# Will this change to a Trainium2 kernel pass its check?

The kernel runs 3 model parts in a row (aimv2, helium, llama1b) on the 8 cores of one Trainium2 chip. It is written with Tile and Bass and kept as a source tree under src/, which a build step joins into one file. The check builds it, runs it in the instruction-level simulator with the race detector on, and compares the outputs with a reference. The source before the change passes.

## The change

~~~diff
--- a/src/aimv2/plan.py
+++ b/src/aimv2/plan.py
@@ -60,7 +60,7 @@
         self.lay(WEIGHTS, arena.WEIGHTS1, arena.WEIGHTS1_END)
         self.lay(SOFTMAX, arena.SOFTMAX1, arena.HEADS1)
         self.lay(HEADS, arena.HEADS1, arena.HIDDEN1)
-        self.lay(WORK, self.lay(ROWS, arena.HIDDEN1, arena.WORK3), arena.WORK3)
-        self.lay(DOWN, arena.WORK3, arena.WORK3_END)
+        self.lay(WORK, self.lay(ROWS, arena.HIDDEN1, arena.DOWN1), arena.DOWN1)
+        self.lay(DOWN, arena.DOWN1, arena.WORK1_END)
         self.receive_end = self.receive(RECEIVE, arena.RECEIVE, arena.RECEIVE_END)
 
--- a/src/common/arena.py
+++ b/src/common/arena.py
@@ -1,5 +1,5 @@
 from src.common.types import BF16, F32, P
-SLAB = 206 * 1024
+SLAB = 207 * 1024
 BANKS = 8
 K = 1024
 ENTRY, ENTRY_KEYS, ENTRY_END = 0, 16 * K, 24 * K
@@ -8,7 +8,7 @@
 SOFTMAX1 = WORK1
 HEADS1 = WORK1 + 8 * K
 HIDDEN1 = WORK1 + 12 * K
-WORK3, WORK3_END = WORK1_END - 11 * K, WORK1_END
+DOWN1 = WORK1_END - 11 * K
 WEIGHTS2, WEIGHTS2_END = 88 * K, 112 * K
 TWIN2, TWIN2_END = WEIGHTS2 + 8 * K, WEIGHTS2 + 16 * K
 WORK2, WORK2_END = 112 * K, 132 * K
--- a/src/llama1b/plan.py
+++ b/src/llama1b/plan.py
@@ -10,12 +10,14 @@
 FRONT_A = {"wqkv0": ([P, FIRST, COLUMNS], BF16)}
 FRONT_B = {"wqkv1": ([P, KT - FIRST, COLUMNS], BF16)}
 BACK = {"wo": ([P, KT, OUT], BF16)}
-EARLY = {"cosn": ([SEQS, 32], BF16), "sinn": ([SEQS, 32], BF16), "xs": ([P, 2, SEQS], BF16)}
-WORK = {
+EARLY = {
+    "cosn": ([SEQS, 32], BF16),
+    "sinn": ([SEQS, 32], BF16),
+    "xs": ([P, 2, SEQS], BF16),
+}
+FRONT = {
     "cosf": ([SEQS, 2, 32], F32),
     "sinf": ([SEQS, 2, 32], F32),
-    "sq": ([P, KT, SEQS], BF16),
-    "xg": ([P, KT, SEQS], BF16),
     "raw": ([SEQS, COLUMNS], F32),
     "turnA": ([SEQS, HEADS + 1, HEAD], F32),
     "turnB": ([SEQS, HEADS + 1, HEAD], F32),
@@ -23,6 +25,10 @@
     "spread": ([P, PAIRS * (ROWS + 8)], BF16),
     "knew": ([P, SEQS], BF16),
     "vnew": ([SEQS, HEAD], BF16),
+}
+TAIL = {
+    "sq": ([P, KT, SEQS], BF16),
+    "xg": ([P, KT, SEQS], BF16),
     "weights": ([ROWS, PAST + SEQS], BF16),
     "weightsT": ([P, TILES, ROWS], BF16),
     "ownT": ([SEQS, ROWS], BF16),
@@ -45,8 +51,8 @@
         self.lay(FRONT_B, arena.WEIGHTS1, arena.WEIGHTS1 + 6 * arena.K)
         self.lay(BACK, arena.RECEIVE, arena.RECEIVE + 8 * arena.K)
         self.lay(EARLY, work_at, arena.WORK2_END)
-        self.lay(WORK, arena.WORK3, arena.WORK3_END)
-        self.receive_end = self.receive(RECEIVE, receive_at, arena.RECEIVE_END)
+        self.lay(FRONT, arena.HIDDEN1, arena.HIDDEN1 + 7 * arena.K)
+        self.lay(TAIL, self.receive(RECEIVE, receive_at, arena.RECEIVE_END), arena.SLAB)
     def w_tile(self, i):
         return self.wqkv[0][:, i, :] if i < FIRST else self.wqkv[1][:, i - FIRST, :]
 
--- a/src/schedule.py
+++ b/src/schedule.py
@@ -103,20 +103,21 @@
         *front(0)[1:], (a_fold.run, a, 2), (a_fold.send, a, 2), (act, a, t0), *rotate(0), (turn, a, t3), (warm, 2, 1),
         (scores, b, 0, 0), (scores, b, 0, 1), (warm, 2, 2), (weights, b, 0, 0), (warm, 2, 1), (weights, b, 0, 1), (turn, a, t0), (warm, 2, 2), *mix(0),
         (down, a, t3), (a_down.send, a, t3), *front(1), (warm, 2, 2),
-        (h_project.run, b, 0), (l_enter.pick, b, c), (l_enter.send, c), (down, a, t0), (a_down.send, a, t0),
+        (h_project.run, b, 0), (l_enter.pick, b, c), (l_enter.send, c),
         (a_fold.run, a, t3), (a_fold.send, a, t3), *rotate(1), keys[0], (scores, b, 1, 0), (scores, b, 1, 1), keys[1],
-        (a_fold.rows, a, 1), (a_fold.rows, a, 2), (warm, 2, 2),
+        (a_fold.rows, a, 1), (a_fold.rows, a, 2),
         (l_enter.gain, c), (l_loads.load_cache, c, "v", [c.xg]), (l_loads.load_back, c, [c.xg]), (l_qkv.products, c, 0), (l_enter.sums, c), (l_enter.roots, c), (l_qkv.products, c, 1),
         (l_outputs.send_rows, a, 1, 2), (l_outputs.send_y1, b, 0),
         (weights, b, 1, 0), (weights, b, 1, 1), (l_qkv.tables, c), (l_qkv.rotate, c), *mix(1), *keys[2:], (a_fold.rows, a, 3),
         (l_outputs.store_y0, a, 1, 2), (l_outputs.store_y1, b, 0),
-        (l_scores.spread, c), *front(2)[:4], (l_scores.scores, c), *front(2)[4:], (a_fold.run, a, t0), (a_fold.rows, a, t0),
-        (l_scores.weights, c), (l_outputs.send_rows, a, 3, 0), (warm, 4, 3),
+        (l_scores.spread, c), *front(2)[:4], (l_scores.scores, c), *front(2)[4:], (l_scores.weights, c), (down, a, t0), (a_down.send, a, t0),
+        (l_outputs.send_rows, a, 3), (warm, 4, 1),
         (h_norm.tables, b, 2), (h_qkv.swap, b, 2), (h_qkv.values, b, 2), (l_mix.turn, c), (h_qkv.rotate, b, 2), (h_project.own_columns, a, b, 2),
-        (warm, 4, 2), (l_mix.values, c), (l_mix.lift, c), (l_mix.send, c), (l_outputs.store_y0, a, 3, 0),
-        (scores, b, 2, 0), (scores, b, 2, 1), (h_project.run, b, 1),
-        (l_outputs.send_y1, b, 1), (weights, b, 2, 0), (weights, b, 2, 1), (warm, 2, 1), *mix(2), (warm, 2, 4),
-        (l_project.run, b, c), (l_project.send, c), (warm, 2, 8), (h_project.run, b, 2), (l_outputs.send_last, b),
-        (l_outputs.store_y1, b, 1), (l_outputs.store_y2, c), (l_outputs.store_last, b),
+        (warm, 4, 2), (l_mix.values, c), (l_mix.lift, c), (l_mix.send, c),
+        (scores, b, 2, 0), (scores, b, 2, 1), (h_project.run, b, 1), (weights, b, 2, 0), (weights, b, 2, 1), (a_fold.run, a, t0), *mix(2),
+        (a_fold.rows, a, t0), (warm, 2, 2),
+        (l_project.run, b, c), (l_project.send, c), (l_outputs.send_y1, b, 1), (l_outputs.send_rows, a, 0),
+        (l_outputs.store_y0, a, 3), (warm, 2, 8), (h_project.run, b, 2), (l_outputs.send_last, b),
+        (l_outputs.store_y2, c), (l_outputs.store_y1, b, 1), (l_outputs.store_y0, a, 0), (l_outputs.store_last, b),
     ]
 
~~~

## Review

The diff moves llama1b tiles from WORK3 into a region at HIDDEN1 and a tail after RECEIVE, and raises SLAB to 207 K. Starting from the hunk in src/common/arena.py: what are the real offsets of WORK1, HIDDEN1, WORK1_END, RECEIVE and RECEIVE_END?

~~~text
$ cat -n src/common/arena.py | sed -n '1,75p'
1	from src.common.types import BF16, F32, P
2	SLAB = 206 * 1024
3	BANKS = 8
4	K = 1024
5	ENTRY, ENTRY_KEYS, ENTRY_END = 0, 16 * K, 24 * K
6	WEIGHTS1, WEIGHTS1_END = 24 * K, 49 * K
7	WORK1, WORK1_END = 49 * K, 88 * K
8	SOFTMAX1 = WORK1
9	HEADS1 = WORK1 + 8 * K
10	HIDDEN1 = WORK1 + 12 * K
11	WORK3, WORK3_END = WORK1_END - 11 * K, WORK1_END
12	WEIGHTS2, WEIGHTS2_END = 88 * K, 112 * K
13	TWIN2, TWIN2_END = WEIGHTS2 + 8 * K, WEIGHTS2 + 16 * K
14	WORK2, WORK2_END = 112 * K, 132 * K
15	CONSTS, CONSTS_END = 132 * K, 136 * K
16	RECEIVE, RECEIVE_END = 136 * K, 206 * K
17	assert RECEIVE_END <= SLAB
18	class Arena:
19	    def __init__(self, nc, stack):
20	        self.nc = nc
21	        self.slab = stack.enter_context(nc.sbuf_tensor("slab", [P, SLAB // 2], BF16))
22	        self.base = nc.sbuf_base - SLAB
23	        self.bank = [stack.enter_context(nc.psum_tensor(f"bank{i}", [P, 512], F32)) for i in range(BANKS)]
24	        self.used = {}
25	    def place(self, name, shape, dtype, at, end=SLAB):
26	        size = 2 if dtype == BF16 else 4
27	        for n in shape[1:]:
28	            size *= n
29	        assert at % 64 == 0 and at + size <= end, (name, at, size, end)
30	        tensor = self.nc.alloc_sbuf_tensor_at(name, list(shape), dtype, offset=self.base + at)
31	        self.used[name] = (at, at + size)
32	        return tensor, -(-(at + size) // 64) * 64
33	    def lay(self, places, at, end, prefix=""):
34	        out = {}
35	        for name, (shape, dtype) in places.items():
36	            out[name], at = self.place(prefix + name, shape, dtype, at, end)
37	        return out, at
38	def wide(bank):
39	    return bank.bitcast(BF16)
~~~

The lines give HIDDEN1 at 61 K, WORK3 and DOWN1 at 77 K, WORK1_END at 88 K, RECEIVE from 136 K to 206 K. From the hunks in src/llama1b/plan.py: which sizes do the moved tiles have, where does the receive area of this layer end, and does the tail fit below SLAB?

~~~text
$ cat -n src/llama1b/plan.py | sed -n '1,60p'
1	from src.common import arena
2	from src.common.places import Places
3	from src.common.types import BF16, CORES, F32, P
4	from src.llama1b.config import COLUMNS, FIRST, HEAD, HEADS, KT, OUT, PAIRS, PAST, ROWS, SEQS, TILES
5	CACHE = {
6	    "kc": ([P, SEQS, TILES, HEAD], BF16),
7	    "vc": ([P, SEQS, TILES, HEAD], BF16),
8	    "keysT": ([P, PAIRS, PAST], BF16),
9	}
10	FRONT_A = {"wqkv0": ([P, FIRST, COLUMNS], BF16)}
11	FRONT_B = {"wqkv1": ([P, KT - FIRST, COLUMNS], BF16)}
12	BACK = {"wo": ([P, KT, OUT], BF16)}
13	EARLY = {"cosn": ([SEQS, 32], BF16), "sinn": ([SEQS, 32], BF16), "xs": ([P, 2, SEQS], BF16)}
14	WORK = {
15	    "cosf": ([SEQS, 2, 32], F32),
16	    "sinf": ([SEQS, 2, 32], F32),
17	    "sq": ([P, KT, SEQS], BF16),
18	    "xg": ([P, KT, SEQS], BF16),
19	    "raw": ([SEQS, COLUMNS], F32),
20	    "turnA": ([SEQS, HEADS + 1, HEAD], F32),
21	    "turnB": ([SEQS, HEADS + 1, HEAD], F32),
22	    "turned": ([SEQS, HEADS + 1, HEAD], BF16),
23	    "spread": ([P, PAIRS * (ROWS + 8)], BF16),
24	    "knew": ([P, SEQS], BF16),
25	    "vnew": ([SEQS, HEAD], BF16),
26	    "weights": ([ROWS, PAST + SEQS], BF16),
27	    "weightsT": ([P, TILES, ROWS], BF16),
28	    "ownT": ([SEQS, ROWS], BF16),
29	    "mixT": ([HEAD, ROWS], BF16),
30	    "mixs": ([P, 2, SEQS], BF16),
31	    "ys": ([SEQS, OUT], BF16),
32	    "mean": ([SEQS, 1], F32),
33	    "r": ([SEQS, 1], F32),
34	    "nmax": ([ROWS, 3], F32),
35	    "rsum": ([ROWS, 3], F32),
36	    "rinv": ([ROWS, 1], F32),
37	}
38	RECEIVE = {"xR": ([P, CORES, 2, SEQS], BF16), "mixR": ([P, CORES, 2, SEQS], BF16), "yN": ([SEQS, CORES, OUT], BF16)}
39	class Plan(Places):
40	    def __init__(self, arena_, work_at, receive_at):
41	        super().__init__(arena_, "l_")
42	        self.at = {}
43	        self.lay(CACHE, arena.ENTRY, arena.ENTRY_END)
44	        self.lay(FRONT_A, arena.TWIN2, arena.TWIN2_END)
45	        self.lay(FRONT_B, arena.WEIGHTS1, arena.WEIGHTS1 + 6 * arena.K)
46	        self.lay(BACK, arena.RECEIVE, arena.RECEIVE + 8 * arena.K)
47	        self.lay(EARLY, work_at, arena.WORK2_END)
48	        self.lay(WORK, arena.WORK3, arena.WORK3_END)
49	        self.receive_end = self.receive(RECEIVE, receive_at, arena.RECEIVE_END)
50	    def w_tile(self, i):
51	        return self.wqkv[0][:, i, :] if i < FIRST else self.wqkv[1][:, i - FIRST, :]
~~~

The arena lines show HIDDEN1 at 61 K and DOWN1 at 77 K as neighbours inside WORK1. From the hunk in src/aimv2/plan.py: which tiles of that layer lie at HIDDEN1 and above, with which sizes, and where does its receive area end?

~~~text
$ cat -n src/aimv2/plan.py | sed -n '1,72p'
1	from src.aimv2.config import HIDDEN, KT, TILES, TOKENS
2	from src.common import arena
3	from src.common.places import Places, per
4	from src.common.types import BF16, CORES, F32, P
5	ENTRY = {
6	    **per(TILES, "x", [P, KT * P], BF16),
7	    **per(TILES, "h", [P, KT * P], BF16),
8	    "hT": ([P, KT, TOKENS], BF16),
9	}
10	SQUARES = per(TILES, "sq", [P, KT, P], BF16)
11	WEIGHTS = {
12	    "w1a": ([P, KT // 2, 3, P], BF16),
13	    "w1b": ([P, KT // 2, 3, P], BF16),
14	    "wo": ([P, KT, P], BF16),
15	    "wg": ([P, KT, HIDDEN], BF16),
16	    "wu": ([P, KT, HIDDEN], BF16),
17	    "wd": ([P, 3, KT * P], BF16),
18	}
19	SOFTMAX = {**per(TILES, "P", [P, TOKENS], BF16), **per(TILES, "PT", [P, TILES, P], BF16)}
20	HEADS = {
21	    "qT": ([P, TOKENS], BF16),
22	    "kT": ([P, TOKENS], BF16),
23	    "v": ([P, TILES, P], BF16),
24	}
25	ROWS = {
26	    **per(2, "tanh", [P, HIDDEN], F32),
27	    **per(2, "gate", [P, HIDDEN], F32),
28	    **per(2, "hid", [P, HIDDEN], BF16),
29	}
30	WORK = {
31	    "xs": ([P, TILES, P], BF16),
32	    **per(TILES, "mixs", [P, P], BF16),
33	    **per(TILES, "x1f", [P, P], F32),
34	    **per(TILES, "x1s", [P, P], BF16),
35	    **per(TILES, "ys", [P, P], BF16),
36	    **per(TILES, "yn", [P, P], BF16),
37	    **per(TILES // 2, "ssq", [P, 2], F32),
38	    **per(TILES // 2, "r", [P, 2], F32),
39	    **per(TILES, "nmax", [P, 1], F32),
40	    **per(TILES, "rsum", [P, 1], F32),
41	    **per(TILES, "rinv", [P, 1], F32),
42	    **per(TILES, "mean", [P, 1], F32),
43	    **per(TILES, "rh", [P, 1], F32),
44	    **per(TILES, "c", [P, 1], F32),
45	}
46	DOWN = {**per(TILES, "dns", [P, KT, P], BF16), **per(TILES, "hidT", [P, 3, P], BF16)}
47	RECEIVE = {
48	    **per(TILES, "mixR", [P, CORES, P], BF16),
49	    **per(TILES, "x1R", [P, CORES, P], BF16),
50	    **per(TILES, "dnR", [P, CORES, P], BF16),
51	    **per(TILES - 1, "zR", [P, CORES, P], BF16),
52	    **per(TILES, "yN", [P, CORES, P], BF16),
53	}
54	class Plan(Places):
55	    def __init__(self, arena_):
56	        super().__init__(arena_, "a_")
57	        self.at = {}
58	        self.lay(ENTRY, arena.ENTRY, arena.ENTRY_END)
59	        self.lay(SQUARES, arena.ENTRY_KEYS, arena.ENTRY_END)
60	        self.lay(WEIGHTS, arena.WEIGHTS1, arena.WEIGHTS1_END)
61	        self.lay(SOFTMAX, arena.SOFTMAX1, arena.HEADS1)
62	        self.lay(HEADS, arena.HEADS1, arena.HIDDEN1)
63	        self.lay(WORK, self.lay(ROWS, arena.HIDDEN1, arena.WORK3), arena.WORK3)
64	        self.lay(DOWN, arena.WORK3, arena.WORK3_END)
65	        self.receive_end = self.receive(RECEIVE, arena.RECEIVE, arena.RECEIVE_END)
~~~

The lines show ROWS (tanh, gate, hid) from HIDDEN1 at 61 K, dns and hidT from 77 K; the diff of src/llama1b/plan.py places FRONT on HIDDEN1. The end of each receive area is not shown. Following these names: where over all of src are hid, hidT, dns, tanh and gate written and read?

~~~text
$ grep -rnE 'hidT|\.hid\b|\.dns|\.tanh|\.gate\b|dnR|receive_end|"hid|HIDDEN =|def rows' src
src/aimv2/config.py:1:TOKENS, WIDTH, HEAD, HIDDEN = 512, 1024, 128, 352
src/aimv2/plan.py:28:    **per(2, "hid", [P, HIDDEN], BF16),
src/aimv2/plan.py:46:DOWN = {**per(TILES, "dns", [P, KT, P], BF16), **per(TILES, "hidT", [P, 3, P], BF16)}
src/aimv2/plan.py:50:    **per(TILES, "dnR", [P, CORES, P], BF16),
src/aimv2/plan.py:65:        self.receive_end = self.receive(RECEIVE, arena.RECEIVE, arena.RECEIVE_END)
src/aimv2/fold.py:9:    n = k.pe.add(matmul.accumulate(nc, out, [(k.consts.ident[:], p.dnR[t][:, r, :]) for r in range(CORES)]))
src/aimv2/fold.py:10:    k.pe.over(p.dnR[t])
src/aimv2/fold.py:17:def rows(k, p, t):
src/aimv2/mlp_down.py:13:            pairs = [(p.wd[0:w, j, c : c + P], p.hidT[t][0:w, j, :]) for j, (_, w) in enumerate(HID)]
src/aimv2/mlp_down.py:17:        n = lane.add(copy(p.dns[t][:, 4 * g : 4 * g + 4, :], bank[:].rearrange("p (i c) -> p i c", i=4)))
src/aimv2/mlp_down.py:19:        lane.over(bank, p.dns[t])
src/aimv2/mlp_down.py:20:    k.pe.over(p.wd, p.hidT[t])
src/aimv2/mlp_down.py:22:    k.exchange.scatter(p.dnR[t][:], p.dns[t][:], "R p S c -> S p R c")
src/aimv2/mlp_up.py:61:    n = k.act.add(nc.scalar.activation(p.tanh[i][:], gate[:, 0:HIDDEN], ACT.Tanh, scale=p.rh[t][:]))
src/aimv2/mlp_up.py:63:    k.take(k.dve, ("gate", i), ("hid", i))
src/aimv2/mlp_up.py:65:    n = k.dve.add(nc.vector.scalar_tensor_tensor(p.gate[i][:], p.tanh[i][:], 1.0, gate[:, 0:HIDDEN], ALU.add, ALU.mult))
src/aimv2/mlp_up.py:67:    k.dve.over(gate, p.tanh[i])
src/aimv2/mlp_up.py:69:    n = k.dve.add(nc.vector.scalar_tensor_tensor(p.hid[i][:], up[:, 0:HIDDEN], p.c[t][:], p.gate[i][:], ALU.mult, ALU.mult))
src/aimv2/mlp_up.py:70:    p.at["hidden", t] = k.give(n, UP[t], ("gate", i))
src/aimv2/mlp_up.py:71:    k.dve.over(up, p.gate[i], p.c[t], p.hid[i])
src/aimv2/mlp_up.py:77:    k.pe.wait(p.at["hidden", t])
src/aimv2/mlp_up.py:78:    n = k.pe.add(matmul.turn_blocks(nc, out, p.hid[i], k.consts.ident, HID))
src/aimv2/mlp_up.py:79:    k.give(n, ("hid", i))
src/aimv2/mlp_up.py:80:    k.pe.over(p.hid[i])
src/aimv2/mlp_up.py:82:    k.act.add(nc.scalar.copy(p.hidT[t][:, 0:2, :], out[:, 0:2, :]))
src/aimv2/mlp_up.py:83:    p.at["turned", t] = k.give(k.act.add(nc.scalar.copy(p.hidT[t][0:96, 2, :], out[0:96, 2, :])), TURN[i])
src/aimv2/mlp_up.py:84:    k.act.over(bank, p.hidT[t])
src/schedule.py:36:        b = h_plan.Plan(k.arena, a.receive_end)
src/schedule.py:37:        c = l_plan.Plan(k.arena, b.work_end, b.receive_end)
src/llama1b/plan.py:49:        self.receive_end = self.receive(RECEIVE, receive_at, arena.RECEIVE_END)
src/helium/plan.py:44:        self.receive_end = self.receive(RECEIVE, receive_at, arena.RECEIVE_END)
~~~

The hunk in src/schedule.py moves down of t0 behind l_scores.weights, which uses the FRONT tiles' layer. From that hunk: what does the old sequence look like in full, and what are t0 and t3?

~~~text
$ cat -n src/schedule.py | sed -n '48,124p'
48	        (consts.first,),
49	        CUT,
50	        (warm, 7, 5), (gains.turn, 7, 1),
51	        CUT,
52	        (a_norm.squares, a, 0, act), (a_norm.squares, a, 1, dve), (a_norm.squares, a, 2, act), (a_norm.squares, a, 3, act),
53	        (a_norm.roots, a, 0, (0,)), (a_norm.scale, a, 0), (a_norm.roots, a, 2, (2, 3)),
54	        (warm, 7, 10), (a_norm.turn, a, 0), (a_norm.copy, a, 0, dve), (warm, 7, 1), (a_norm.turn, a, 1), (a_norm.copy, a, 1, act),
55	        (a_norm.scale, a, 2), (a_qkv.gains, a, dve, range(2)),
56	        (warm, 7, 3), (a_norm.turn, a, 2), (a_norm.copy, a, 2, act), (a_norm.turn, a, 3), (a_norm.copy, a, 3, dve), (warm, 7, 2),
57	        (a_loads.load_rest, a),
58	        (h_loads.load_front, b, 0, []),
59	        (a_qkv.gains, a, act, (2, 3)), (a_qkv.gains, a, dve, range(4, 8)),
60	        (a_qkv.products, a),
61	        (a_qkv.copies, a),
62	        CUT,
63	        (consts.rest,),
64	        CUT,
65	    ]
66	def aimv2(k, a, b, c):
67	    t1, t2, t3, t0 = 1, 2, 3, 0
68	    s, e, w, m, m_send = a_att.scores, a_att.exponents, a_att.weights, a_att.mix, a_att.send
69	    on_dve, on_act = (lambda t: (a_att.copy, a, t, k.dve)), (lambda t: (a_att.copy, a, t, k.act))
70	    o, o_send = a_project.run, a_project.send
71	    gain = lambda lane, w, tiles: (a_up.gains, a, lane, w, tiles)
72	    u, sums, roots, act, turn, down, sq = a_up.products, a_up.sums, a_up.roots, a_up.activate, a_up.turn, a_down.run, a_up.squares
73	    return [
74	        (s, a, t1), (s, a, t2), (s, a, t3), (s, a, t0), (e, a, t1), (e, a, t2), (warm, 4, 2), (w, a, t1), (e, a, t3), (warm, 5, 2),
75	        on_dve(t1), (m, a, t1), (m_send, a, t1), (w, a, t2), (warm, 6, 1), on_act(t2), (e, a, t0), (m, a, t2), (m_send, a, t2),
76	        (w, a, t3), (warm, 5, 2), on_dve(t3), (m, a, t3), (m_send, a, t3), (w, a, t0), (warm, 6, 1), on_act(t0),
77	        (warm, 4, 5), (o, a, t1), (o_send, a, t1), gain(k.dve, a.wg, range(3)), (m, a, t0), (m_send, a, t0), (o, a, t2), (o_send, a, t2),
78	        gain(k.dve, a.wg, range(3, 8)), gain(k.act, a.wu, range(2)), (o, a, t3), (o_send, a, t3),
79	        gain(k.dve, a.wu, range(4, 8)), gain(k.act, a.wu, range(2, 4)),
80	        CUT, (gains.turn, 7, 2), CUT, (warm, 4, 3),
81	        (sq, a, t1, k.dve), (h_loads.load_front, b, 1, [a.sq[1]]), (h_loads.load_back, b, [a.sq[1]]),
82	        (u, a, t1, 0), (sums, a, t1), (roots, a, t1), (u, a, t1, 1), (act, a, t1), (o, a, t0), (o_send, a, t0),
83	        (sq, a, t2, k.dve), (u, a, t2, 0), (sums, a, t2), (roots, a, t2), (turn, a, t1), (warm, 2, 1),
84	        (down, a, t1), (a_down.send, a, t1), (u, a, t2, 1), (act, a, t2), (sq, a, t3, k.act), (h_weights.add_up, b, (0, 1)),
85	        (u, a, t3, 0), (sums, a, t3), (roots, a, t3), (turn, a, t2), (down, a, t2), (a_down.send, a, t2),
86	        (a_fold.run, a, t1), (a_fold.send, a, t1), (h_weights.add_up, b, range(2, 8)),
87	        (u, a, t3, 1), (sq, a, t0, k.act), (h_weights.angles, b), (act, a, t3), (u, a, t0, 0), (sums, a, t0), (roots, a, t0), (u, a, t0, 1),
88	    ]
89	def helium(k, a, b, c):
90	    u, act, turn, down, sq, sums, roots = a_up.products, a_up.activate, a_up.turn, a_down.run, a_up.squares, a_up.sums, a_up.roots
91	    t0, t3 = 0, 3
92	    def rotate(t):
93	        return [(h_norm.tables, b, t), (h_qkv.swap, b, t), (h_qkv.values, b, t), (h_qkv.rotate, b, t), (h_project.own_columns, a, b, t)]
94	    def mix(t):
95	        return [(h_att.mix, b, t, 0), (h_att.mix, b, t, 1), (h_att.send, b, t)]
96	    def front(t):
97	        return [(h_norm.squares, a, b, t), (h_qkv.products, a, b, t, 0), (h_norm.sums, b, t), (h_norm.roots, b, t),
98	                (h_qkv.products, a, b, t, 1), (h_qkv.rounded, b, t)]
99	    scores, weights = h_att.scores, h_att.weights
100	    keys = l_cache.steps(k, c)
101	    return [
102	        *front(0)[:1], (l_loads.load_cache, c, "k", [b.sq[0]]), (l_loads.load_front, c, [b.sq[0]]),
103	        *front(0)[1:], (a_fold.run, a, 2), (a_fold.send, a, 2), (act, a, t0), *rotate(0), (turn, a, t3), (warm, 2, 1),
104	        (scores, b, 0, 0), (scores, b, 0, 1), (warm, 2, 2), (weights, b, 0, 0), (warm, 2, 1), (weights, b, 0, 1), (turn, a, t0), (warm, 2, 2), *mix(0),
105	        (down, a, t3), (a_down.send, a, t3), *front(1), (warm, 2, 2),
106	        (h_project.run, b, 0), (l_enter.pick, b, c), (l_enter.send, c), (down, a, t0), (a_down.send, a, t0),
107	        (a_fold.run, a, t3), (a_fold.send, a, t3), *rotate(1), keys[0], (scores, b, 1, 0), (scores, b, 1, 1), keys[1],
108	        (a_fold.rows, a, 1), (a_fold.rows, a, 2), (warm, 2, 2),
109	        (l_enter.gain, c), (l_loads.load_cache, c, "v", [c.xg]), (l_loads.load_back, c, [c.xg]), (l_qkv.products, c, 0), (l_enter.sums, c), (l_enter.roots, c), (l_qkv.products, c, 1),
110	        (l_outputs.send_rows, a, 1, 2), (l_outputs.send_y1, b, 0),
111	        (weights, b, 1, 0), (weights, b, 1, 1), (l_qkv.tables, c), (l_qkv.rotate, c), *mix(1), *keys[2:], (a_fold.rows, a, 3),
112	        (l_outputs.store_y0, a, 1, 2), (l_outputs.store_y1, b, 0),
113	        (l_scores.spread, c), *front(2)[:4], (l_scores.scores, c), *front(2)[4:], (a_fold.run, a, t0), (a_fold.rows, a, t0),
114	        (l_scores.weights, c), (l_outputs.send_rows, a, 3, 0), (warm, 4, 3),
115	        (h_norm.tables, b, 2), (h_qkv.swap, b, 2), (h_qkv.values, b, 2), (l_mix.turn, c), (h_qkv.rotate, b, 2), (h_project.own_columns, a, b, 2),
116	        (warm, 4, 2), (l_mix.values, c), (l_mix.lift, c), (l_mix.send, c), (l_outputs.store_y0, a, 3, 0),
117	        (scores, b, 2, 0), (scores, b, 2, 1), (h_project.run, b, 1),
118	        (l_outputs.send_y1, b, 1), (weights, b, 2, 0), (weights, b, 2, 1), (warm, 2, 1), *mix(2), (warm, 2, 4),
119	        (l_project.run, b, c), (l_project.send, c), (warm, 2, 8), (h_project.run, b, 2), (l_outputs.send_last, b),
120	        (l_outputs.store_y1, b, 1), (l_outputs.store_y2, c), (l_outputs.store_last, b),
121	    ]
~~~

Hid tiles are read by PE in turn at src/aimv2/mlp_up.py:78, both turns stand before front(1) in src/schedule.py, while down of t0 reads wd and hidT. From the b argument in src/schedule.py:36: what does src/helium/plan.py lay in WORK1, WEIGHTS1 and the receive area?

~~~text
$ cat -n src/helium/plan.py | sed -n '1,56p'
1	from src.common import arena
2	from src.common.places import Places, per
3	from src.common.types import BF16, CORES, F32, P
4	from src.helium.config import COLUMNS, HEADS, KT, OUT, OUT_KT, TILES
5	WEIGHTS = {
6	    "wqkv": ([P, KT, COLUMNS], BF16),
7	    "wtwin": ([P, KT, COLUMNS], BF16),
8	    "wo": ([P, OUT_KT, OUT], BF16),
9	}
10	WORK = {
11	    "cosn": ([P, TILES, 64], BF16),
12	    "sinn": ([P, TILES, 64], BF16),
13	    "cosf": ([P, TILES, 64, 2], F32),
14	    "sinf": ([P, TILES, 64, 2], F32),
15	    "qkT": ([P, HEADS + 1, TILES * P], BF16),
16	    "v": ([P, TILES, P], BF16),
17	    **per(TILES, "zown", [P, 2, P], BF16),
18	    **per(TILES, "table", [P, 2, P], F32),
19	    **per(TILES, "diag", [P, P], F32),
20	    **per(2, "qkb", [P, 3 * P], BF16),
21	    **per(TILES, "mixs", [P, HEADS, P], BF16),
22	    **per(TILES, "ys", [P, OUT], BF16),
23	    **per(TILES, "mean", [P, 1], F32),
24	    **per(TILES, "r", [P, 1], F32),
25	    **per(TILES * HEADS, "nmax", [P, 1], F32),
26	    **per(TILES * HEADS, "rsum", [P, 1], F32),
27	    **per(TILES * HEADS, "rinv", [P, 1], F32),
28	}
29	SOFTMAX = {**per(3, "P", [P, TILES * P], BF16), **per(3, "PT", [P, TILES, P], BF16)}
30	SQUARES = per(2, "sq", [P, KT, P], BF16)
31	ROTARY = {"turnA": ([P, 3, P], F32), "turnB": ([P, 3, P], F32)}
32	RECEIVE = {
33	    **per(TILES, "mixR", [P, CORES, HEADS, P], BF16),
34	    **per(TILES, "yN", [P, CORES, OUT], BF16),
35	}
36	class Plan(Places):
37	    def __init__(self, arena_, receive_at):
38	        super().__init__(arena_, "h_")
39	        self.at = {}
40	        self.lay(WEIGHTS, arena.WEIGHTS2, arena.WEIGHTS2_END)
41	        self.work_end = self.lay(WORK, arena.WORK2, arena.WORK2_END)
42	        self.lay(ROTARY, self.lay(SOFTMAX, arena.SOFTMAX1, arena.HEADS1), arena.HEADS1)
43	        self.lay(SQUARES, arena.HEADS1, arena.HIDDEN1)
44	        self.receive_end = self.receive(RECEIVE, receive_at, arena.RECEIVE_END)
~~~

The helium plan lists its shapes by constant. From the shapes in src/llama1b/plan.py: which values do COLUMNS, FIRST, HEADS, KT, PAIRS, PAST, ROWS, SEQS and TILES have over src?

~~~text
$ grep -rnE '^[A-Z0-9_, ]+ = [-0-9A-Z(P]|def (over|wait|take|give|add|free|after|receive|lay|scatter|gather|send|own)\b|sbuf_base' src
src/main.py:2:EIGHT = ("core_a", "core_b", "hbm")
src/aimv2/config.py:1:TOKENS, WIDTH, HEAD, HIDDEN = 512, 1024, 128, 352
src/aimv2/config.py:2:TILES = TOKENS // 128
src/aimv2/config.py:3:ORDER = (1, 2, 3, 0)
src/aimv2/config.py:4:KT = WIDTH // 128
src/aimv2/config.py:5:EPS = 1e-05
src/aimv2/config.py:6:SCALE = 0.088388348
src/aimv2/config.py:7:GAIN_A, GAIN_M = 0, 8
src/aimv2/config.py:8:HID = ((0, 128), (128, 128), (256, 96))
src/aimv2/config.py:9:STAT = 0
src/aimv2/project.py:17:def send(k, p, t):
src/aimv2/fold.py:4:BANK = (4, 2, 2, 2)
src/aimv2/fold.py:15:def send(k, p, t):
src/aimv2/attention.py:5:TURN = (4, 7)
src/aimv2/attention.py:6:MIX = (5, 6)
src/aimv2/attention.py:50:def send(k, p, t):
src/aimv2/mlp_down.py:4:BANKS = (2, 3)
src/aimv2/mlp_down.py:21:def send(k, p, t):
src/aimv2/mlp_up.py:5:GATE, UP = (6, 4, 6, 4), (7, 5, 7, 5)
src/aimv2/mlp_up.py:6:TURN = (0, 1)
src/aimv2/qkv.py:3:Q, K, V = 4, 5, 6
src/common/arena.py:2:SLAB = 206 * 1024
src/common/arena.py:3:BANKS = 8
src/common/arena.py:4:K = 1024
src/common/arena.py:5:ENTRY, ENTRY_KEYS, ENTRY_END = 0, 16 * K, 24 * K
src/common/arena.py:6:WEIGHTS1, WEIGHTS1_END = 24 * K, 49 * K
src/common/arena.py:7:WORK1, WORK1_END = 49 * K, 88 * K
src/common/arena.py:8:SOFTMAX1 = WORK1
src/common/arena.py:9:HEADS1 = WORK1 + 8 * K
src/common/arena.py:10:HIDDEN1 = WORK1 + 12 * K
src/common/arena.py:11:WORK3, WORK3_END = WORK1_END - 11 * K, WORK1_END
src/common/arena.py:12:WEIGHTS2, WEIGHTS2_END = 88 * K, 112 * K
src/common/arena.py:13:TWIN2, TWIN2_END = WEIGHTS2 + 8 * K, WEIGHTS2 + 16 * K
src/common/arena.py:14:WORK2, WORK2_END = 112 * K, 132 * K
src/common/arena.py:15:CONSTS, CONSTS_END = 132 * K, 136 * K
src/common/arena.py:16:RECEIVE, RECEIVE_END = 136 * K, 206 * K
src/common/arena.py:22:        self.base = nc.sbuf_base - SLAB
src/common/arena.py:33:    def lay(self, places, at, end, prefix=""):
src/common/gains.py:3:FIRST = (("aimv2_g_a", 8), ("aimv2_g_m", 8))
src/common/gains.py:4:SECOND = (("helium_g_a", 16), ("llama1b_g_a", 16))
(100 lines in all)
~~~

The helium plan places sq tiles at HEADS1, softmax and rotary tiles from SOFTMAX1, nothing by name at HIDDEN1 or DOWN1; constants of llama1b were cut off. From BANKS at src/aimv2/mlp_down.py:4: how does down claim and release banks 2 and 3, and on what does it wait?

~~~text
$ cat -n src/aimv2/mlp_down.py | sed -n '1,24p'
1	from src.aimv2.config import HID
2	from src.common import matmul
3	from src.common.types import P
4	BANKS = (2, 3)
5	def run(k, p, t):
6	    nc = k.nc
7	    k.pe.wait(p.at["turned", t])
8	    for g, (lane, copy) in enumerate(((k.act, nc.scalar.copy), (k.dve, nc.vector.tensor_copy))):
9	        bank = k.bank[BANKS[g]]
10	        k.take(k.pe, BANKS[g])
11	        for i in range(4):
12	            c = (4 * g + i) * P
13	            pairs = [(p.wd[0:w, j, c : c + P], p.hidT[t][0:w, j, :]) for j, (_, w) in enumerate(HID)]
14	            inst = matmul.accumulate(nc, bank[:, i * P : (i + 1) * P], pairs)
15	        n = k.pe.add(inst)
16	        lane.wait(n)
17	        n = lane.add(copy(p.dns[t][:, 4 * g : 4 * g + 4, :], bank[:].rearrange("p (i c) -> p i c", i=4)))
18	        k.give(n, BANKS[g])
19	        lane.over(bank, p.dns[t])
20	    k.pe.over(p.wd, p.hidT[t])
21	def send(k, p, t):
22	    k.exchange.scatter(p.dnR[t][:], p.dns[t][:], "R p S c -> S p R c")
~~~

Down of t0 will follow l_scores.scores and l_scores.weights in the changed order. From these calls in the hunk of src/schedule.py: which banks do they hold, through which take and give calls, and does any bank stay held across down?

~~~text
$ cat -n src/llama1b/scores.py | sed -n '1,75p'
1	from src.common import softmax
2	from src.common.arena import wide
3	from src.common.types import ACT, ALU
4	from src.llama1b.config import HEAD, HEADS, PAIRS, PAST, ROWS, SCALE, SEQS
5	TURN, PASTS, NEW = 3, 2, 3
6	def spread(k, c):
7	    nc, pe, act = k.nc, k.pe, k.act
8	    bank, ident = k.bank[TURN], k.consts.ident
9	    k.take(pe, TURN)
10	    pe.wait(c.at["rotated"])
11	    out = wide(bank)[:, 0 : (HEADS + 1) * SEQS].rearrange("p (h b) -> p h b", h=HEADS + 1)
12	    for h in range(HEADS + 1):
13	        for s in range(2):
14	            inst = nc.tensor.transpose(out[s * HEAD : (s + 1) * HEAD, h, :], c.turned[:, h, :], ident[0:SEQS, 0:SEQS])
15	    n = pe.add(inst)
16	    pe.over(c.turned)
17	    act.wait(n)
18	    k.take(act, "llama tables")
19	    matrix = c.spread[:].rearrange("p (j c) -> p j c", j=PAIRS)
20	    for s in range(2):
21	        rows = slice(s * HEAD, (s + 1) * HEAD)
22	        src = out[rows, 0:HEADS, s::2].rearrange("p h j -> p j h")
23	        act.add(nc.scalar.activation(matrix[rows, :, 4 * s : 4 * s + HEADS], src, ACT.Copy, scale=SCALE))
24	    c.at["spread"] = k.give(act.add(nc.scalar.copy(c.knew[:], out[:, HEADS, :])), TURN)
25	    act.over(bank, c.spread, c.knew)
26	def scores(k, c):
27	    nc, pe = k.nc, k.pe
28	    past, new, ident = k.bank[PASTS], k.bank[NEW], k.consts.ident
29	    k.take(pe, PASTS, NEW)
30	    pe.wait(c.at["spread"], *(c.at[x] for x in c.at if x[0] == "keys"))
31	    for j in range(PAIRS):
32	        one = dict(start=j == 0, stop=j == PAIRS - 1)
33	        inst = nc.tensor.matmul(past[0:ROWS, :], c.spread[:, j * ROWS : (j + 1) * ROWS], c.keysT[:, j, :], **one)
34	    c.at["scored"] = pe.add(inst)
35	    for j in range(PAIRS):
36	        nc.tensor.matmul(new[0:ROWS, 0:SEQS], c.spread[:, j * ROWS : (j + 1) * ROWS], c.knew[:], start=j == 0, stop=False)
37	    c.at["scored new"] = pe.add(nc.tensor.matmul(new[0:ROWS, 0:SEQS], ident[0:ROWS, 0:ROWS], k.consts.own_key[:], start=False, stop=True))
38	    pe.over(c.spread, c.knew, c.keysT, past, new)
39	def weights(k, c):
40	    nc, act, dve = k.nc, k.act, k.dve
41	    past, new = k.bank[PASTS], k.bank[NEW]
42	    dve.wait(c.at["scored"])
43	    dve.add(softmax.negated_max(nc, c.nmax[:, 0:1], past[0:ROWS, :]))
44	    dve.wait(c.at["scored new"])
45	    n = dve.add(softmax.negated_max(nc, c.nmax[:, 1:2], new[0:ROWS, 0:SEQS]))
46	    dve.wait(n)
47	    n = dve.add(nc.vector.tensor_tensor(c.nmax[:, 2:3], c.nmax[:, 0:1], c.nmax[:, 1:2], ALU.min))
48	    act.wait(n)
49	    act.add(softmax.exponents(nc, c.weights[:, 0:PAST], past[0:ROWS, :], c.nmax[:, 2:3], c.rsum[:, 0:1]))
50	    n = act.add(softmax.exponents(nc, c.weights[:, PAST:], new[0:ROWS, 0:SEQS], c.nmax[:, 2:3], c.rsum[:, 1:2]))
51	    k.give(n, PASTS, NEW)
52	    act.over(past, new, c.nmax)
53	    dve.wait(n)
54	    n = dve.add(nc.vector.tensor_tensor(c.rsum[:, 2:3], c.rsum[:, 0:1], c.rsum[:, 1:2], ALU.add))
55	    dve.wait(n)
56	    c.at["weighed"] = softmax.divide(k, c.weights[:], c.rsum[:, 2:3], c.rinv[:])
57	    dve.over(c.weights, c.rsum, c.rinv)
~~~

Scores takes banks 2 and 3 and weights gives both before the moved down, so these banks do not block it; own spread cells beyond the written slices need an earlier writer. From c.spread and the llama tables token in src/llama1b/scores.py: where are the moved tiles first written, and after what waits?

~~~text
$ grep -rnE 'llama tables|c\.spread|memset|c\.(cosf|sinf|raw|turnA|turnB|turned|vnew|sq|xg)\b|c\.at\[|keysT|^(COLUMNS|KT|HEADS|FIRST|OUT|PAST|SEQS|ROWS|PAIRS|WIDTH|TILES|HEAD|PAIRS).* = |"enter|cosn' src/llama1b
src/llama1b/mix.py:9:    pe.wait(c.at["weighed"])
src/llama1b/mix.py:18:    c.at["weights turned"] = k.give(dve.add(nc.vector.tensor_copy(c.weightsT[:], past)), BANK)
src/llama1b/mix.py:24:    pe.wait(c.at["weights turned"], c.at["vnew"])
src/llama1b/mix.py:25:    nc.tensor.matmul(mix[0:HEAD, 0:ROWS], c.vnew[:], c.ownT[:], start=True, stop=False)
src/llama1b/mix.py:32:    pe.over(c.vnew, c.ownT, c.weightsT, c.vc)
src/llama1b/mix.py:34:    c.at["mixed"] = k.give(dve.add(nc.vector.tensor_copy(c.mixT[:], mix[0:HEAD, 0:ROWS])), MIX)
src/llama1b/mix.py:40:    pe.wait(c.at["mixed"])
src/llama1b/config.py:1:SEQS, WIDTH, HEAD, HEADS, PAST = 16, 2048, 64, 4, 512
src/llama1b/config.py:2:KT = 16
src/llama1b/config.py:3:FIRST = 10
src/llama1b/config.py:4:TILES = PAST // 128
src/llama1b/config.py:5:PAIRS = SEQS // 2
src/llama1b/config.py:6:COLUMNS = (HEADS + 2) * HEAD
src/llama1b/config.py:7:ROWS = SEQS * HEADS
src/llama1b/config.py:8:OUT = 256
src/llama1b/plan.py:8:    "keysT": ([P, PAIRS, PAST], BF16),
src/llama1b/plan.py:13:EARLY = {"cosn": ([SEQS, 32], BF16), "sinn": ([SEQS, 32], BF16), "xs": ([P, 2, SEQS], BF16)}
src/llama1b/enter.py:21:    c.at["gained"] = k.dve.add(k.nc.vector.tensor_tensor(c.xg[:], x, columns, ALU.mult))
src/llama1b/enter.py:22:    k.dve.over(c.xg)
src/llama1b/enter.py:23:    c.at["squared"] = k.dve.add(k.nc.vector.tensor_tensor(c.sq[:], x, x, ALU.mult))
src/llama1b/enter.py:24:    k.dve.over(c.xR, c.sq)
src/llama1b/enter.py:28:    k.pe.wait(c.at["squared"])
src/llama1b/enter.py:29:    c.at["summed"] = k.pe.add(matmul.accumulate(k.nc, bank[0:SEQS, 0:1], [(c.sq[:, i, :], column) for i in range(KT)]))
src/llama1b/enter.py:30:    k.pe.over(c.sq, bank)
src/llama1b/enter.py:32:    k.dve.wait(c.at["summed"])
src/llama1b/enter.py:36:    c.at["rooted"] = k.pool.add(norms.inverse_root(k, c.r[:], c.mean[:]))
src/llama1b/cache.py:17:    dst = c.keysT[:, first : first + 2, :].rearrange("p j (t c) -> p j t c", t=TILES)
src/llama1b/cache.py:18:    c.at["keys", first] = k.give(lane.add(copy(dst, out)), number)
src/llama1b/cache.py:19:    lane.over(bank, c.keysT)
src/llama1b/scores.py:10:    pe.wait(c.at["rotated"])
src/llama1b/scores.py:14:            inst = nc.tensor.transpose(out[s * HEAD : (s + 1) * HEAD, h, :], c.turned[:, h, :], ident[0:SEQS, 0:SEQS])
src/llama1b/scores.py:16:    pe.over(c.turned)
src/llama1b/scores.py:18:    k.take(act, "llama tables")
src/llama1b/scores.py:19:    matrix = c.spread[:].rearrange("p (j c) -> p j c", j=PAIRS)
src/llama1b/scores.py:24:    c.at["spread"] = k.give(act.add(nc.scalar.copy(c.knew[:], out[:, HEADS, :])), TURN)
src/llama1b/scores.py:25:    act.over(bank, c.spread, c.knew)
src/llama1b/scores.py:30:    pe.wait(c.at["spread"], *(c.at[x] for x in c.at if x[0] == "keys"))
src/llama1b/scores.py:33:        inst = nc.tensor.matmul(past[0:ROWS, :], c.spread[:, j * ROWS : (j + 1) * ROWS], c.keysT[:, j, :], **one)
src/llama1b/scores.py:34:    c.at["scored"] = pe.add(inst)
src/llama1b/scores.py:36:        nc.tensor.matmul(new[0:ROWS, 0:SEQS], c.spread[:, j * ROWS : (j + 1) * ROWS], c.knew[:], start=j == 0, stop=False)
(66 lines in all)
~~~

The listing was cut at 40 of 66 lines, so the first writer of spread and the giver of the llama tables token stay open; spread at 61 K plus 5248 bytes crosses gate and hid. From c.spread at src/llama1b/scores.py:19: which line over src clears it, and who gives that token?

~~~text
$ grep -rnE 'llama tables|\.spread\b|memset|l_[a-z]+\.(clear|zero|prepare|early)|c\.(ownT|cosf|sinf|raw)\b|sbuf_tensor|def (tables|first|rest|take|give|over)\b' src
src/schedule.py:113:        (l_scores.spread, c), *front(2)[:4], (l_scores.scores, c), *front(2)[4:], (a_fold.run, a, t0), (a_fold.rows, a, t0),
src/common/arena.py:21:        self.slab = stack.enter_context(nc.sbuf_tensor("slab", [P, SLAB // 2], BF16))
src/common/arena.py:30:        tensor = self.nc.alloc_sbuf_tensor_at(name, list(shape), dtype, offset=self.base + at)
src/common/core.py:15:    def take(self, lane, *names):
src/common/core.py:24:    def give(self, mark, *names):
src/common/lanes.py:22:    def over(self, *tensors):
src/common/consts.py:29:def first(k):
src/common/consts.py:31:    k.give(k.dve.add(nc.vector.memset(c.blank[:], 0.0)), "blank")
src/common/consts.py:32:    n = k.dve.add(nc.vector.memset(c.ones[:], 1.0))
src/common/consts.py:35:    k.pool.add(nc.gpsimd.memset(c.exponent[:], -0.5))
src/common/consts.py:36:def rest(k):
src/common/consts.py:39:    k.pool.add(g.memset(c.zeros[:], 0.0))
src/common/consts.py:41:        k.pool.add(g.memset(c.stat[:, i : i + 1], value))
src/llama1b/mix.py:17:    dve.add(nc.vector.tensor_copy(c.ownT[:], own))
src/llama1b/mix.py:19:    dve.over(bank, c.ownT, c.weightsT)
src/llama1b/mix.py:25:    nc.tensor.matmul(mix[0:HEAD, 0:ROWS], c.vnew[:], c.ownT[:], start=True, stop=False)
src/llama1b/mix.py:32:    pe.over(c.vnew, c.ownT, c.weightsT, c.vc)
src/llama1b/scores.py:18:    k.take(act, "llama tables")
src/llama1b/scores.py:19:    matrix = c.spread[:].rearrange("p (j c) -> p j c", j=PAIRS)
src/llama1b/scores.py:25:    act.over(bank, c.spread, c.knew)
src/llama1b/scores.py:33:        inst = nc.tensor.matmul(past[0:ROWS, :], c.spread[:, j * ROWS : (j + 1) * ROWS], c.keysT[:, j, :], **one)
src/llama1b/scores.py:36:        nc.tensor.matmul(new[0:ROWS, 0:SEQS], c.spread[:, j * ROWS : (j + 1) * ROWS], c.knew[:], start=j == 0, stop=False)
src/llama1b/scores.py:38:    pe.over(c.spread, c.knew, c.keysT, past, new)
src/llama1b/qkv.py:6:def tables(k, c):
src/llama1b/qkv.py:9:        pool.add(g.tensor_copy(c.cosf[:, i, :], c.cosn[:]))
src/llama1b/qkv.py:10:        pool.add(g.tensor_scalar(c.sinf[:, i, :], c.sinn[:], sign, None, ALU.mult))
src/llama1b/qkv.py:11:    k.give(pool.add(g.memset(c.spread[:], 0.0)), "llama tables")
src/llama1b/qkv.py:12:    pool.over(c.cosn, c.sinn, c.cosf, c.sinf, c.spread)
src/llama1b/qkv.py:24:        c.at["raw"] = k.give(k.act.add(nc.scalar.activation(c.raw[:], bank[0:SEQS, 0:COLUMNS], ACT.Copy, scale=c.r[:])), BANK)
src/llama1b/qkv.py:25:        k.act.over(bank, c.r, c.raw)
src/llama1b/qkv.py:28:    heads = c.raw[:, 0 : N * HEAD].rearrange("b (h s e) -> b h s e", h=N, s=2)
src/llama1b/qkv.py:29:    cos = c.cosf[:].unsqueeze(1).to_broadcast([SEQS, N, 2, 32])
src/llama1b/qkv.py:32:    k.take(dve, "llama tables")
src/llama1b/qkv.py:35:        sin = c.sinf[:, s, :].unsqueeze(1).to_broadcast([SEQS, N, 32])
src/llama1b/qkv.py:37:    c.at["vnew"] = dve.add(nc.vector.tensor_copy(c.vnew[:], c.raw[:, N * HEAD :]))
src/llama1b/qkv.py:38:    dve.over(c.raw, c.cosf, c.sinf, c.vnew)
src/helium/norm.py:30:def tables(k, b, t):
~~~

The result shows tables in src/llama1b/qkv.py clears spread on pool and gives the token, behind l_enter.roots in list order. From down's take of banks 2 and 3 between front(2) and swap, and from fold's bank 4 before mix(2): which banks do the helium steps take and give in src/helium?

~~~text
$ grep -rnE 'k\.(take|give)\(|^[A-Z_, ]+ = [0-9(]|^def (products|rounded|swap|values|rotate|scores|weights|mix|run)' src/helium
src/helium/norm.py:4:BANK = (0, 1)
src/helium/norm.py:7:    k.take(k.dve, ("sq", t % 2))
src/helium/norm.py:13:    k.take(k.pe, number)
src/helium/norm.py:16:    b.at["summed", t] = k.give(n, ("sq", t % 2))
src/helium/norm.py:21:    n = k.give(k.dve.add(norms.add_eps(nc.vector, b.mean[t][:], bank[:, 0:1], EPS)), BANK[t % 2])
src/helium/norm.py:33:    k.take(k.pe, number)
src/helium/norm.py:42:    b.at["tabled", t] = k.give(n, number)
src/helium/config.py:1:TOKENS, HEAD, HEADS = 384, 128, 2
src/helium/config.py:3:KT = 8
src/helium/config.py:4:OUT = 256
src/helium/config.py:5:OUT_KT = 16
src/helium/config.py:6:COLUMNS = 512
src/helium/config.py:7:EPS = 1e-06
src/helium/config.py:8:SCALE = 0.088388348
src/helium/config.py:9:GAIN = 0
src/helium/config.py:10:STAT = 1
src/helium/project.py:4:BANK = (2, 5, 4)
src/helium/project.py:8:def run(k, b, t):
src/helium/project.py:11:    k.take(k.pe, number)
src/helium/project.py:19:    b.at["projected", t] = k.give(k.act.add(nc.scalar.copy(b.ys[t][:], out)), number)
src/helium/attention.py:5:SCORES, TURN = ((4, 5), (4, 5), (6, 7)), (0, 1)
src/helium/attention.py:8:def scores(k, b, t, h):
src/helium/attention.py:11:    k.take(k.pe, number)
src/helium/attention.py:18:    k.take(k.act, ("P", slot(t, h)))
src/helium/attention.py:21:    k.give(n, number)
src/helium/attention.py:23:def weights(k, b, t, h):
src/helium/attention.py:29:    k.take(k.pe, number)
src/helium/attention.py:33:    k.give(n, ("P", slot(t, h)))
src/helium/attention.py:35:    k.take(k.dve, ("PT", slot(t, h)))
src/helium/attention.py:37:    b.at["copied", i] = k.give(k.dve.add(nc.vector.tensor_copy(turned[:, 0 : t + 1, :], out)), number)
src/helium/attention.py:39:def mix(k, b, t, h):
src/helium/attention.py:42:    k.take(k.pe, number)
src/helium/attention.py:45:    k.give(n, ("PT", slot(t, h)))
src/helium/attention.py:48:    k.give(k.act.add(nc.scalar.copy(b.mixs[t][:, h, :], bank[:, 0:P])), number)
src/helium/weights.py:6:        k.take(k.act, "gains2")
src/helium/qkv.py:4:RAW, SWAPPED = (4, 4, 6), (5, 5, 7)
src/helium/qkv.py:8:def products(k, a, b, t, part):
src/helium/qkv.py:13:        k.take(k.pe, number)
src/helium/qkv.py:21:def rounded(k, b, t):
src/helium/qkv.py:23:    k.take(k.act, ("qkb", t % 2))
(49 lines in all)
~~~

The listing shows helium banks 6 and 7 for tile 2, and TOKENS 384, HEADS 2, OUT 256; it was cut at 40 of 49 lines. The exchange, output queues and SBUF limit were not read and stay open.

## Verdict

1. FRONT moves to 61 K, over tanh, gate and hid; TAIL moves behind the receive area; down and fold of t0 run later.
2. FRONT needs 256+256+1536+1280+1280+640+1152+64+128 = 6592 bytes, below the 7040 of ROWS, so it touches no aimv2 WORK tile. DOWN still has 11 K at 77 K, now without llama1b tiles, so late hidT and dns are safe.
3. Receive: 136 K + 19 x 2 K + 24 K + 5 K = 203 K, if areas follow one another. TAIL needs 3776 bytes with rounding to 64, below 4096. It fits under 207 K.
4. Hid's last reader is PE in turn (mlp_up.py:78), listed before l_enter.sums on PE. Likely DVE, then pool in roots, follow it, and tables on pool (qkv.py:9-11) overwrites after that. Raw is written by ACT after the products.
5. Scores takes banks 2 and 3; weights gives both (scores.py:51) before down takes them (mlp_down.py:10). Helium front 2 uses 6 and 0, and swap of tile 2 uses 7. Fold of t0 uses 4, while helium scores 2 uses 6 and 7 and project 1 uses 5. No held bank was found to block.
6. Open: the additional 1 K of SBUF, the exchange's counts under the new send order, and the output queues were not read. The heaviest risk is the slab size; it likely fits.

Forecast: passes.

## The check

~~~text
tile_stack_aimv2_helium_llama1b.py: 44 modules, 1512 lines
Relative error of output 0 in the simulator: 4.038e-03
Relative error of output 1 in the simulator: 6.257e-03
Relative error of output 2 in the simulator: 7.531e-03
1 passed
~~~

## What the pass rests on

The run passed, with errors of 4.038e-03, 6.257e-03 and 7.531e-03. It does not show which wait carries this. From def take and def give at src/common/core.py:15 and 24: does a take see only marks given earlier, and what happens when a holder has not yet given?

~~~text
$ cat -n src/common/core.py | sed -n '1,60p'
1	from src.common.arena import Arena
2	from src.common.consts import Consts
3	from src.common.lanes import Lanes
4	from src.common.stream import Stream
5	class Core(Lanes):
6	    def __init__(self, tc, ins, outs, stack):
7	        super().__init__(tc)
8	        self.nc, self.ins, self.outs = tc.nc, ins, outs
9	        self.arena = Arena(tc.nc, stack)
10	        self.bank = self.arena.bank
11	        self.consts = Consts(self.arena, self.touched)
12	        self.stream = Stream(tc)
13	        self.exchange = None
14	        self.held, self.busy = {}, set()
15	    def take(self, lane, *names):
16	        self.wait_for(lane, *names)
17	        for name in names:
18	            if isinstance(name, int):
19	                assert name not in self.busy, f"bank {name} is still in use"
20	                self.busy.add(name)
21	    def wait_for(self, lane, *names):
22	        assert not self.busy & set(names), f"of banks {names} one is still in use"
23	        lane.wait(*(self.held.get(name) for name in names))
24	    def give(self, mark, *names):
25	        for name in names:
26	            self.held[name] = mark
27	            self.busy.discard(name)
28	        return mark
~~~

Beside take and give, the steps call over on tiles and banks. From def over at src/common/lanes.py:22: does over order accesses to overlapping tiles, or is it only a mark of the end of use that gives no wait to a later writer?

~~~text
$ cat -n src/common/lanes.py | sed -n '1,50p'
1	from contextlib import contextmanager
2	from dataclasses import dataclass
3	@dataclass(frozen=True)
4	class Mark:
5	    lane: "Lane"
6	    section: int
7	    n: int
8	class Lane:
9	    def __init__(self, tc, engine, name):
10	        self.engine, self.sem = engine, tc.alloc_semaphore(name)
11	        self.n, self.section, self.done = 0, 0, None
12	    def begin(self, section, done):
13	        self.n, self.section, self.done = 0, section, done
14	    def add(self, inst):
15	        inst.then_inc(self.sem, 1)
16	        self.n += 1
17	        return Mark(self, self.section, self.n)
18	    def wait(self, *marks):
19	        for m in marks:
20	            if m is not None and m.section == self.section:
21	                self.engine.wait_ge(m.lane.sem, m.n)
22	    def over(self, *tensors):
23	        self.done.setdefault((self.sem, self.n), []).extend(t[:] for t in tensors)
24	class Lanes:
25	    def __init__(self, tc):
26	        nc = tc.nc
27	        self.tc, self.sections = tc, 0
28	        self.touched = {}
29	        self.pe = Lane(tc, nc.tensor, "pe")
30	        self.act = Lane(tc, nc.scalar, "act")
31	        self.dve = Lane(tc, nc.vector, "dve")
32	        self.pool = Lane(tc, nc.gpsimd, "pool")
33	        self.all = (self.pe, self.act, self.dve, self.pool)
34	    @contextmanager
35	    def section(self, name):
36	        self.sections += 1
37	        self.touched.clear()
38	        done = {}
39	        for lane in self.all:
40	            lane.begin(self.sections, done)
41	        with self.tc.tile_critical(name=name, done=done):
42	            yield
43	            for lane in self.all:
44	                if lane.n:
45	                    lane.over(*self.touched.values())
~~~

The placement of TAIL behind the receive area keeps weights away from dns of t0, which down writes between l_scores.weights and l_mix.turn. From the reads at src/llama1b/mix.py:9-19: which instruction reads the weights tile, and on which marks does it wait?

~~~text
$ cat -n src/llama1b/mix.py | sed -n '1,36p'
1	from src.common.arena import wide
2	from src.common.types import P
3	from src.llama1b.config import HEAD, HEADS, PAST, ROWS, SEQS, TILES
4	BANK, MIX = 3, 2
5	def turn(k, c):
6	    nc, pe, dve = k.nc, k.pe, k.dve
7	    bank, ident = k.bank[BANK], k.consts.ident
8	    k.take(pe, BANK)
9	    pe.wait(c.at["weighed"])
10	    past = wide(bank)[:, 0 : TILES * ROWS].rearrange("p (t c) -> p t c", t=TILES)
11	    own = wide(bank)[0:SEQS, TILES * ROWS : (TILES + 1) * ROWS]
12	    for t in range(TILES):
13	        nc.tensor.transpose(past[:, t, :], c.weights[:, t * P : (t + 1) * P], ident[0:ROWS, 0:ROWS])
14	    n = pe.add(nc.tensor.transpose(own, c.weights[:, PAST:], ident[0:ROWS, 0:ROWS]))
15	    pe.over(c.weights)
16	    dve.wait(n)
17	    dve.add(nc.vector.tensor_copy(c.ownT[:], own))
18	    c.at["weights turned"] = k.give(dve.add(nc.vector.tensor_copy(c.weightsT[:], past)), BANK)
19	    dve.over(bank, c.ownT, c.weightsT)
20	def values(k, c):
21	    nc, pe, dve = k.nc, k.pe, k.dve
22	    mix = k.bank[MIX]
23	    k.take(pe, MIX)
24	    pe.wait(c.at["weights turned"], c.at["vnew"])
25	    nc.tensor.matmul(mix[0:HEAD, 0:ROWS], c.vnew[:], c.ownT[:], start=True, stop=False)
26	    for b in range(SEQS):
27	        cols = slice(b * HEADS, (b + 1) * HEADS)
28	        for t in range(TILES):
29	            last = b == SEQS - 1 and t == TILES - 1
30	            inst = nc.tensor.matmul(mix[0:HEAD, cols], c.vc[:, b, t, :], c.weightsT[:, t, cols], start=False, stop=last)
31	    n = pe.add(inst)
32	    pe.over(c.vnew, c.ownT, c.weightsT, c.vc)
33	    dve.wait(n)
34	    c.at["mixed"] = k.give(dve.add(nc.vector.tensor_copy(c.mixT[:], mix[0:HEAD, 0:ROWS])), MIX)
35	    dve.over(mix, c.mixT)
36	def lift(k, c):
~~~

The lines show take asserts on busy banks, over files tensors under the lane's semaphore and count in done, which section hands to tile_critical, and l_mix.turn calls take for bank 3 and wait for weighed before it reads weights, where wait skips a mark of another section. This try asks whether the separate placement of TAIL is what keeps the later down of t0 from destroying the weights tile.

Placed at DOWN1, sq and xg take bytes 0 to 1023 and weights 1024 to 2079, while dns of t0 takes 0 to 2047. After l_scores.weights, down's DVE copy writes bytes 1024 to 2047 (src/aimv2/mlp_down.py:17). It follows the division on DVE, and l_mix.turn takes bank 3, so PE likely reads after that copy. The accesses are ordered, but PE should find bytes written through dns: likely a bad read, no race.

~~~diff
--- a/src/llama1b/plan.py
+++ b/src/llama1b/plan.py
@@ -52,7 +52,8 @@
         self.lay(BACK, arena.RECEIVE, arena.RECEIVE + 8 * arena.K)
         self.lay(EARLY, work_at, arena.WORK2_END)
         self.lay(FRONT, arena.HIDDEN1, arena.HIDDEN1 + 7 * arena.K)
-        self.lay(TAIL, self.receive(RECEIVE, receive_at, arena.RECEIVE_END), arena.SLAB)
+        self.receive(RECEIVE, receive_at, arena.RECEIVE_END)
+        self.lay(TAIL, arena.DOWN1, arena.WORK1_END)
     def w_tile(self, i):
         return self.wqkv[0][:, i, :] if i < FIRST else self.wqkv[1][:, i - FIRST, :]
 
~~~

Bad read: the build should succeed, and the simulator should stop at the PE transposes of weights in src/llama1b/mix.py:13 or 14, with a message that the bytes are potentially conflicting with dns of tile 0.

~~~text
tile_stack_aimv2_helium_llama1b.py: 44 modules, 1513 lines
E   concourse.bass_interp.WorkerRaceCondition: Worker process crashed during simulation: 1 (exit code 1), 2 (exit code 1), 3 (exit code 1), 4 (exit code 1), 5 (exit code 1), 6 (exit code 1), 7 (exit code 1), 8 (exit code 1)
E   Worker 1 raised bass_rust.RaceCondition: Single-core race (core 0)
E   WRITE(timed_kernel/a_dns0_195) without proper synchronization with prior op WRITE(timed_kernel/l_weights_311) which is DVE instruction #131, but this WRITE is only synchronized with DVE instructions through #130.
E   Prior Instruction I-1991 : DVE TensorScalarPtr wait:S[DMASW0_88]>=16 out=[dt.bfloat16@timed_kernel/l_weights_311_set:[[528, 64], [1, 528]]] in=[dt.bfloat16@timed_kernel/l_weights_311_set:[[528, 64], [1, 528]], dt.float32@timed_kernel/l_rinv_321_set:[[1, 64], [1, 1]]] op0=AluOpType.mult reverse0=False op1=AluOpType.bypass reverse1=False apply_transpose=False is_tensor_scalar_addr=False is_scalar_tensor_tensor=False is_tensor_tensor_scan=False negate_second_output=False  update:S[dve]++1 layer=timed_kernel
E   Current Instruction I-2021 : DVE TensorCopy wait:S[pe]>=131 out=[dt.bfloat16@timed_kernel/a_dns0_195_set+512:[[1024, 128], [1, 512]]] in=[dt.float32@bank3_set:[[512, 128], [1, 512]]]  update:S[dve]++1 layer=timed_kernel
E   Prior WRITE AP: PhysicalAccessPattern(ap=[[528, 64], [1, 528]], offset=0, dtype=dt.bfloat16, dynamic_ap_info=None, memref='timed_kernel/l_weights_311', memsetref='timed_kernel/l_weights_311_set', shape_register=None, bass_ap=None)
E   Current WRITE AP: PhysicalAccessPattern(ap=[[1024, 128], [1, 512]], offset=512, dtype=dt.bfloat16, dynamic_ap_info=None, memref='timed_kernel/a_dns0_195', memsetref='timed_kernel/a_dns0_195_set', shape_register=None, bass_ap=None)
E   Shadow view of prior WRITE:1081
E   Shadow view of current WRITE:1084
E   Prior Instruction Traceback:
E     File "test_sim_stack_aimv2_helium_llama1b.py", line 1161, in test_tile_stack_aimv2_helium_llama1b
E       _rtest()
E     File "test_sim_stack_aimv2_helium_llama1b.py", line 867, in test_tile_stack_aimv2_helium_llama1b
E       _ret = tile_stack_aimv2_helium_llama1b_kernel(tc, ins, outs)
E     File "src/main.py:14, in tile_stack_aimv2_helium_llama1b_kernel
E       schedule__run(tc, ins, outs)
E     File "src/schedule.py:43, in schedule__run
E       common_play__play(k, "helium", schedule__helium(k, a, b, c))
E     File "src/common/play.py:17, in common_play__play
E       flush()
E     File "src/common/play.py:10, in flush
E       fn(k, *args)
E     File "src/llama1b/scores.py:56, in llama1b_scores__weights
E       c.at["weighed"] = common_softmax__divide(k, c.weights[:], c.rsum[:, 2:3], c.rinv[:])
E     File "src/common/softmax.py:9, in common_softmax__divide
E       return k.dve.add(k.nc.vector.tensor_scalar(p, p, inverse, None, common_types__ALU.mult))
E   Current Instruction Traceback:
E     File "test_sim_stack_aimv2_helium_llama1b.py", line 1161, in test_tile_stack_aimv2_helium_llama1b
E       _rtest()
E     File "test_sim_stack_aimv2_helium_llama1b.py", line 867, in test_tile_stack_aimv2_helium_llama1b
E       _ret = tile_stack_aimv2_helium_llama1b_kernel(tc, ins, outs)
E     File "src/main.py:14, in tile_stack_aimv2_helium_llama1b_kernel
E       schedule__run(tc, ins, outs)
E     File "src/schedule.py:43, in schedule__run
E       common_play__play(k, "helium", schedule__helium(k, a, b, c))
E     File "src/common/play.py:17, in common_play__play
E       flush()
E     File "src/common/play.py:10, in flush
E       fn(k, *args)
E     File "src/aimv2/mlp_down.py:17, in aimv2_mlp_down__run
E       n = lane.add(copy(p.dns[t][:, 4 * g : 4 * g + 4, :], bank[:].rearrange("p (i c) -> p i c", i=4)))
E   caused by RuntimeError: in instruction I-2021: OpDebugInfo(OpDebugInfoData { op_name: None, tensorizer_id: None, filename: Some("tile_stack_aimv2_helium_llama1b.py"), lineno: Some(429), bass_funcname: Some("aimv2_mlp_down__run"), kernel_name: Some("test_tile_stack_aimv2_helium_llama1b:timed_kernel"), 
E   (The other workers' errors are in this exception's `raised`, and on stderr.)
1 failed
~~~

## Why

The changed schedule lists down of tile 0 after l_scores.weights. In src/llama1b/plan.py TAIL, with the weights tile, lies behind the receive area and FRONT at HIDDEN1, so neither shares bytes with DOWN. With TAIL at DOWN1 instead, the run raised RaceCondition between the DVE writes of l_weights and a_dns0. This bears out TAIL's placement; no run isolates FRONT's placement or the order on banks 2 and 3.

The try slipped in calling these accesses ordered: the copy waited for pe 131 and was synchronized with DVE only through #130, while the division was #131.

Llama1b work tiles sharing bytes with DOWN held with down of tile 0 listed before l_enter.gain; TAIL sharing them failed with it listed after l_scores.weights, where separate bytes held.

Read before the verdict: src/common/arena.py:1-75, src/llama1b/plan.py:1-60, src/aimv2/plan.py:1-72, src/schedule.py:48-124, src/helium/plan.py:1-56, src/aimv2/mlp_down.py:1-24, src/llama1b/scores.py:1-75.
